# Will this change to a Trainium2 kernel pass its check?

The kernel runs 3 model parts in a row (whispd, granmoe, helium) on the 8 cores of one Trainium2 chip. It is written with Tile and Bass and kept as a source tree under src/, which a build step joins into one file. The check builds it, runs it in the instruction-level simulator with the race detector on, and compares the outputs with a reference. The source before the change passes.

## The change

~~~diff
--- a/src/common/stream.py
+++ b/src/common/stream.py
@@ -1,6 +1,6 @@
 RING = 8
 class Load:
-    def __init__(self, name, dst, src, after=(), ahead=5):
+    def __init__(self, name, dst, src, after=(), ahead=RING):
         self.name, self.dst, self.src, self.after, self.ahead = name, dst, src, after, ahead
 def slot(k, i):
     return k.sem(f"stream.{i % RING}")
--- a/src/granmoe/experts.py
+++ b/src/granmoe/experts.py
@@ -52,6 +52,7 @@
 def emit(k, index):
     order = tokens.ORDER
     products(k, 0, order, index)
+    fold.expert(k, 1, index)
     hidden(k, 0)
     for e in range(1, EXPERTS):
         products(k, e, order[:4], index)
--- a/src/granmoe/loads.py
+++ b/src/granmoe/loads.py
@@ -1,9 +1,12 @@
+from src.common.exchange import WITHIN
 from src.common.stream import Load
 from src.granmoe.config import BLOCKS, EXPERTS
+from src.whispd.handover import ARRIVED
 def vectors(k):
     gain = k.ins["granmoe_g_m"]
     rows = [(k.t.moe_gain_in[:, s : s + n], gain[f : f + 128 * n].rearrange("(p c) -> p c", c=n)) for s, f, n in BLOCKS]
     return rows + [(k.t.gates[:], k.ins["granmoe_gates"][:, :])]
+GATES = {"wu0.2": (("heads2", WITHIN), ("heads2.left", WITHIN)), "wu1.0": (("y0", ARRIVED),)}
 def block(slot):
     return slot // 2 * 2
 def weights(k):
@@ -16,6 +19,7 @@
                 out += [Load(f"{short}{e}.{s + c}", dst[:, s + c : s + c + 2, :], rows[:, c : c + 2, :]) for c in range(0, n, 2)]
         rows, dst = k.ins["granmoe_w_down"][e].rearrange("(p c) n -> p c n", c=4), getattr(k.t, f"wd{e}")
         out += [Load(f"wd{e}.{c}", dst[:, c, :], rows[:, c, :]) for c in range(4)]
-    first = next(i for i, load in enumerate(out) if load.name.startswith("wg1"))
-    return out[:first], out[first:]
+    for load in out:
+        load.after = GATES.get(load.name, ())
+    return out
 
--- a/src/schedule.py
+++ b/src/schedule.py
@@ -10,8 +10,7 @@
 from src.whispd import biases, cross_attn, cross_kv, cross_q, handover, loads, mlp, norms, out_proj, qkv, self_attn
 NORM = 18
 def emit(k):
-    early, late = granmoe_loads.weights(k)
-    every = loads.weights(k) + early + helium_loads.caches(k) + late + helium_loads.weights(k)
+    every = loads.weights(k) + granmoe_loads.weights(k) + helium_loads.caches(k) + helium_loads.weights(k)
     index = {load.name: i for i, load in enumerate(every)}
     enter(k, every)
     whispd(k, index)
@@ -107,7 +106,6 @@
     mlp.seed(k)
     warm.spin(k, 36, bank=3)
     granmoe_tokens.gain(k)
-    fold.expert(k, 0, index)
     consts.emit_folds(k)
     cache.rotation(k)
     out_proj.project(k, "heads2", index, "wco", t.mix_all2)
@@ -120,13 +118,11 @@
     tables.logs(k)
     mlp.down(k, index)
     handover.scatter(k)
-    fold.expert(k, 1, index)
+    fold.expert(k, 0, index)
     handover.emit(k)
 def granmoe(k, index):
     cache.zeros(k)
     exchange.blank_elsewhere(k, k.t.y0_rest, k.t.y1, k.t.y2)
-    for n in range(3):
-        cache.keys(k, n, index)
     granmoe_tokens.turned(k)
     granmoe_tokens.factor(k)
     tables.silu(k)
@@ -135,9 +131,11 @@
     combine.part(k)
 def helium(k, index):
     tables.logs(k)
-    warm.spin(k, 16, bank=3)
     combine.scatter_helium(k)
+    cache.keys(k, 0, index)
+    cache.keys(k, 1, index)
     combine.gather_helium(k)
+    cache.keys(k, 2, index)
     warm.spin(k, 16, bank=4)
     helium_tokens.emit(k)
     combine.scattered(k)
--- a/src/whispd/loads.py
+++ b/src/whispd/loads.py
@@ -1,4 +1,5 @@
-from src.common.stream import Load
+from src.common.exchange import WITHIN
+from src.common.stream import RING, Load
 from src.common.vectors import as_row, by_partition
 from src.whispd import config as c
 GAINS = {"g_a": c.GAIN_A, "b_a": c.BIAS_A, "g_c": c.GAIN_C, "b_c": c.BIAS_C, "g_m": c.GAIN_M, "b_m": c.BIAS_M}
@@ -19,14 +20,18 @@
     return [vector(k, v) for v in GROUPS[name]]
 def below_x(k):
     return [(k.t.x[96:97, i, :], as_row(k.ins["whispd_b_o"][:])) for i in range(2)]
-def _rows(k, dst, name, pieces=1):
+def _rows(k, dst, name, pieces=1, aheads=(), after=()):
     w, src, n = getattr(k.t, dst), k.ins["whispd_" + name].rearrange("(p c) n -> p c n", c=6), 6 // pieces
-    return [Load(f"{dst}.{i}", w[:, n * i : n * i + n, :], src[:, n * i : n * i + n, :], ahead=6 if pieces == 6 else 5) for i in range(pieces)]
+    out = [Load(f"{dst}.{i}", w[:, n * i : n * i + n, :], src[:, n * i : n * i + n, :]) for i in range(pieces)]
+    for load, ahead in zip(out, aheads):
+        load.ahead = ahead
+    out[0].after = after
+    return out
 def weights(k):
     mem = k.ins["whispd_mem"].rearrange("(p i) d -> p i d", p=128)
     mem = [Load(f"mem.{a}", k.t.mem[:, a:b, :], mem[:, a:b, :]) for a, b in ((0, 1), (1, 3), (3, 6))]
     down = k.ins["whispd_w_down"].rearrange("(m p) n -> p m n", p=128)
-    down = [Load(f"wdown.{m}", k.t.wdown[:, m, :], down[:, m, :], ahead=6) for m in range(6)]
+    down = [Load(f"wdown.{m}", k.t.wdown[:, m, :], down[:, m, :], ahead=3 if m < 3 else RING) for m in range(6)]
     return [
         Load("x", k.t.x[0:96], k.ins["whispd_x"].rearrange("(p r) d -> r p d", p=2)),
         mem[0],
@@ -38,9 +43,9 @@
         *_rows(k, "wv", "w_v"),
         mem[2],
         *_rows(k, "wo", "w_o", 6),
-        *_rows(k, "wcq", "w_cq"),
-        *_rows(k, "wco", "w_co", 6),
-        *_rows(k, "wup", "w_up", 6),
+        *_rows(k, "wcq", "w_cq", after=(("heads", WITHIN), ("heads.left", WITHIN))),
+        *_rows(k, "wco", "w_co", 6, (5,) * 6),
+        *_rows(k, "wup", "w_up", 6, (5, 5, 5, 5, 3, 3)),
         *down,
     ]
 
~~~

## Review

The diff changes Load.ahead, Load.after and the order of expert folds and cache.keys. src/common/stream.py is the first file of the diff: how do ahead and after turn into waits, and how are the eight stream semaphores shared?

~~~text
$ cat -n src/common/stream.py | sed -n '1,70p'
1	RING = 8
2	class Load:
3	    def __init__(self, name, dst, src, after=(), ahead=5):
4	        self.name, self.dst, self.src, self.after, self.ahead = name, dst, src, after, ahead
5	def slot(k, i):
6	    return k.sem(f"stream.{i % RING}")
7	def complete(k, engine, i):
8	    engine.wait_ge(slot(k, i), 16 * (i // RING + 1))
9	def issue(k, loads, first=0, end=None):
10	    for i, load in list(enumerate(loads))[first:end]:
11	        for name, count in load.after:
12	            k.sp.wait_ge(k.sem(name), count)
13	        for before in sorted({i - load.ahead, i - RING}):
14	            if before >= 0:
15	                complete(k, k.sp, before)
16	        k.sp.dma_start(out=load.dst, in_=load.src).then_inc(slot(k, i), 16)
17	def need(k, engine, index, name):
18	    complete(k, engine, index[name])
~~~

The diff moves fold.expert and cache.keys calls in src/schedule.py. Lines 1 to 80 of that file: in what order do the stages run?

~~~text
$ cat -n src/schedule.py | sed -n '1,80p'
1	from src.common import consts, exchange, stream, tables, vectors, warm
2	from src.common.order import wait
3	from src.granmoe import combine, experts, fold
4	from src.granmoe import loads as granmoe_loads
5	from src.granmoe import tokens as granmoe_tokens
6	from src.helium import attend, cache, output
7	from src.helium import loads as helium_loads
8	from src.helium import qkv as helium_qkv
9	from src.helium import tokens as helium_tokens
10	from src.whispd import biases, cross_attn, cross_kv, cross_q, handover, loads, mlp, norms, out_proj, qkv, self_attn
11	NORM = 18
12	def emit(k):
13	    early, late = granmoe_loads.weights(k)
14	    every = loads.weights(k) + early + helium_loads.caches(k) + late + helium_loads.weights(k)
15	    index = {load.name: i for i, load in enumerate(every)}
16	    enter(k, every)
17	    whispd(k, index)
18	    granmoe(k, index)
19	    helium(k, index)
20	    settle(k)
21	def enter(k, every):
22	    stream.issue(k, every, 0, 1)
23	    vectors.fetch(k, k.sp, "gain", loads.group(k, "gain"))
24	    stream.issue(k, every, 1)
25	    tables.logs(k)
26	    k.locate()
27	    vectors.fetch(k, k.pool, "keys", loads.group(k, "keys"))
28	    consts.emit(k)
29	    consts.below_keys(k, 0, 3)
30	    vectors.fetch(k, k.pool, "values", loads.group(k, "values"))
31	    vectors.fetch(k, k.pool, "out", loads.below_x(k))
32	    exchange.meet(k)
33	    for name in ("cross", "mlp"):
34	        vectors.fetch(k, k.pool, name, loads.group(k, name))
35	    vectors.fetch(k, k.pool, "granmoe", granmoe_loads.vectors(k))
36	    vectors.fetch(k, k.pool, "helium", helium_loads.vectors(k))
37	def whispd(k, index):
38	    self_attention(k, index)
39	    cross_attention(k, index)
40	    feed_forward(k, index)
41	def self_attention(k, index):
42	    t = k.t
43	    wait(k, k.pe, ("consts.pool", 1), ("consts.dve", 2))
44	    warm.spin(k, 30, bank=3)
45	    norms.statistics(k, index)
46	    norms.normalize(k)
47	    cross_kv.turned(k, 0, index)
48	    cross_kv.lifted(k, 0)
49	    norms.first_gains(k)
50	    qkv.seed(k)
51	    biases.keys(k)
52	    norms.turn_in(k)
53	    cross_kv.product_keys(k, 0, index)
54	    cross_kv.keys_copied(k, 0)
55	    consts.below_keys(k, 3, 8)
56	    cross_kv.product_values(k, 0, index)
57	    cross_kv.values_copied(k, 0)
58	    qkv.queries(k, index)
59	    qkv.keys(k, index)
60	    cross_kv.turned(k, 1, index)
61	    cross_kv.lifted(k, 1)
62	    self_attn.scores(k)
63	    self_attn.maxima(k)
64	    consts.below_keys(k, 8, 12)
65	    qkv.values(k, index)
66	    self_attn.rows(k)
67	    biases.values(k)
68	    self_attn.shift(k)
69	    self_attn.mix(k)
70	    cross_kv.product_keys(k, 1, index)
71	    self_attn.turned(k)
72	    cross_kv.keys_copied(k, 1)
73	    out_proj.gather(k, "heads", t.mix_t, t.mix_all, ("self.dve", 7))
74	    source_tiles(k, index)
75	    out_proj.project(k, "heads", index, "wo", t.mix_all)
76	def source_tiles(k, index):
77	    for i in range(1, 4):
78	        cross_kv.turned(k, i + 1, index)
79	        cross_kv.lifted(k, i + 1)
80	        if i > 1:
~~~

The diff adds fold.expert(k, 1, index) after products of expert 0 in emit of src/granmoe/experts.py. In that file: which loads and tiles do products, hidden and emit use, and in what order?

~~~text
$ cat -n src/granmoe/experts.py | sed -n '1,75p'
1	from src.common import exchange
2	from src.common.kinds import FN, MUL
3	from src.common.matmul import chain
4	from src.common.order import wait
5	from src.common.stream import need
6	from src.common.transpose import turn
7	from src.granmoe import fold, tokens
8	from src.granmoe.config import EXPERTS
9	from src.granmoe.loads import block
10	def products(k, e, slots, index):
11	    t, ring, order = k.t, e % 2, tokens.ORDER
12	    seen = {(w, block(slot)) for w in ("wg", "wu") for slot in order[: order.index(slots[0])]}
13	    for slot in slots:
14	        if e == 0:
15	            wait(k, k.pe, ("cache.copied", 1), ("cache.copied_dve", 2))
16	            tokens.ready(k, k.pe, slot)
17	        if slot == 0:
18	            wait(k, k.pe, ("moe.fd", 4 * e + 4))
19	        for w, bank, done, used in (("wg", 4, "moe.g", "moe.silu"), ("wu", 6, "moe.u", "moe.hid")):
20	            if slot == order[0] and e >= 2:
21	                wait(k, k.pe, (used, e - 1))
22	            if (w, block(slot)) not in seen:
23	                need(k, k.pe, index, f"{w}{e}.{block(slot)}")
24	                seen.add((w, block(slot)))
25	            last = k.pe.matmul(k.ps[bank + ring][:, :], lhsT=t.h_m[:, slot, :], rhs=getattr(t, f"{w}{e}")[:, slot, :], start=slot == order[0], stop=slot == order[-1], skip_group_check=True)
26	            if slot == order[-1]:
27	                last.then_inc(k.sem(done), 1)
28	def hidden(k, e):
29	    t, ring = k.t, e % 2
30	    wait(k, k.act, ("moe.g", e + 1), ("moe.hid", max(e - 1, 0)), ("moe.rs", 2))
31	    k.act.activation(out=t.silu[:, ring, :], in_=k.ps[4 + ring][:, :], func=FN.Silu, scale=t.moe_rstd[:, 0:1]).then_inc(k.sem("moe.silu"), 1)
32	    wait(k, k.dve, ("moe.u", e + 1), ("moe.silu", e + 1), ("moe.t", max(e - 1, 0)), ("moe.gated", 1))
33	    k.dve.scalar_tensor_tensor(out=t.hidden[:, ring, :], in0=k.ps[6 + ring][:, :], scalar=t.gated[:, e : e + 1], in1=t.silu[:, ring, :], op0=MUL, op1=MUL).then_inc(k.sem("moe.hid"), 1)
34	def turned(k, e):
35	    t, ring = k.t, e % 2
36	    wait(k, k.pe, ("moe.hid", e + 1), ("moe.hid_t", max(e - 1, 0)))
37	    turn(k.pe, [(k.pb[2 + ring][:, 128 * c : 128 * c + 128], t.hidden[:, ring, c:512:4]) for c in range(4)], t.ident).then_inc(k.sem("moe.t"), 1)
38	    wait(k, k.dve, ("moe.t", e + 1))
39	    if e == 0:
40	        exchange.left(k, k.dve, *((name, exchange.WITHIN) for name in ("slices", "heads", "heads2")))
41	    k.dve.tensor_copy(out=t.hidden_t[:, ring], in_=k.pb[2 + ring][:, 0:512].rearrange("f (c t) -> f c t", c=4)).then_inc(k.sem("moe.hid_t"), 1)
42	def down(k, e, index):
43	    t = k.t
44	    wait(k, k.pe, ("moe.hid_t", e + 1))
45	    for n in (0, 1):
46	        for c in range(4):
47	            if n == 0:
48	                need(k, k.pe, index, f"wd{e}.{c}")
49	            last = chain(k.pe, k.ps[n][:, :], [(t.hidden_t[:, e % 2, c, :], getattr(t, f"wd{e}")[:, c, 512 * n : 512 * n + 512])], opens=e == 0 and c == 0)
50	        if e == EXPERTS - 1:
51	            last.then_inc(k.sem("moe.y"), 1)
52	def emit(k, index):
53	    order = tokens.ORDER
54	    products(k, 0, order, index)
55	    hidden(k, 0)
56	    for e in range(1, EXPERTS):
57	        products(k, e, order[:4], index)
58	        turned(k, e - 1)
59	        if e < 3:
60	            fold.expert(k, e + 1, index)
61	        products(k, e, order[4:], index)
62	        hidden(k, e)
63	        down(k, e - 1, index)
64	    turned(k, EXPERTS - 1)
65	    down(k, EXPERTS - 1, index)
~~~

In stream.py lines 13 to 16 ahead throttles the sp queue. In experts.py line 15 the tensor engine waits for cache.copied 1 and cache.copied_dve 2 before expert 0, while the diff moves cache.keys into helium, behind that wait. From the diff's cache.keys: does src/helium/cache.py make these increments in keys?

~~~text
$ cat -n src/helium/cache.py | sed -n '1,60p'
1	from src.common.kinds import ADD, FREE, MUL
2	from src.common.order import wait
3	from src.common.stream import need
4	from src.common.transpose import turn
5	from src.helium.config import E
6	GROUP = 8
7	def zeros(k):
8	    wait(k, k.pool, ("mlp.down", 2))
9	    for i, (tensor, value) in enumerate(((k.t.q_sparse, 0.0), (k.t.ones_all, 1.0))):
10	        wait(k, k.pool, ("cache.zero", i))
11	        k.pool.memset(tensor[:], value).then_inc(k.sem("cache.zero"), 1)
12	def rotation(k):
13	    t, dve, d = k.t, k.dve, k.sem("rot.dve")
14	    even, odd = slice(0, 127, 2), slice(1, 128, 2)
15	    wait(k, dve, ("vec.helium", 80))
16	    dve.tensor_copy(out=t.hel_gain[:], in_=t.hel_gain_in[:]).then_inc(d, 1)
17	    dve.tensor_reduce(out=t.turn_by[:, 0:1], in_=t.ident[:, even], axis=FREE, op=ADD).then_inc(d, 1)
18	    dve.tensor_copy(out=t.turn_by[:, 3:4], in_=t.cos_in[:]).then_inc(d, 1)
19	    dve.wait_ge(d, 3)
20	    dve.tensor_scalar(out=t.turn_by[:, 1:2], in0=t.turn_by[:, 0:1], scalar1=2.0, scalar2=-1.0, op0=MUL, op1=ADD).then_inc(d, 1)
21	    dve.wait_ge(d, 4)
22	    dve.tensor_tensor(out=t.turn_by[:, 2:3], in0=t.turn_by[:, 1:2], in1=t.sin_in[:], op=MUL).then_inc(d, 1)
23	    dve.tensor_scalar(out=t.turned_cos[:], in0=t.ident[:], scalar1=t.turn_by[:, 3:4], scalar2=None, op0=MUL).then_inc(d, 1)
24	    dve.wait_ge(d, 6)
25	    for out, src in ((even, odd), (odd, even)):
26	        dve.scalar_tensor_tensor(out=t.turn_all[:, out], in0=t.ident[:, src], scalar=t.turn_by[:, 2:3], in1=t.turned_cos[:, out], op0=MUL, op1=ADD).then_inc(d, 1)
27	def keys(k, n, index):
28	    t, bank = k.t, k.pb[5 + n]
29	    need(k, k.pe, index, f"k_cache.{n}")
30	    turn(k.pe, [(bank[:, E * i : E * i + E], t.k_cache[:, GROUP * n + i, :]) for i in range(GROUP)], t.ident).then_inc(k.sem("cache.turned"), 1)
31	    engine = k.act if n == 1 else k.dve
32	    wait(k, engine, ("cache.turned", n + 1), ("mlp.down", 2))
33	    copy = engine.copy if n == 1 else engine.tensor_copy
34	    copy(out=t.keys_t[:, GROUP * n : GROUP * n + GROUP, 0:E], in_=bank[:, :].rearrange("e (b s) -> e b s", b=GROUP)).then_inc(k.sem("cache.copied" if n == 1 else "cache.copied_dve"), 1)
~~~

From experts.py line 15: which lines of src increment or wait for cache.copied and cache.copied_dve, and which lines call into the cache module, so that it can be seen whether another writer could satisfy the waits before the moved calls?

~~~text
$ grep -rnE 'cache\.|cache import|copied' src
src/schedule.py:54:    cross_kv.keys_copied(k, 0)
src/schedule.py:57:    cross_kv.values_copied(k, 0)
src/schedule.py:72:    cross_kv.keys_copied(k, 1)
src/schedule.py:82:            cross_kv.keys_copied(k, i)
src/schedule.py:84:        cross_kv.values_copied(k, i)
src/schedule.py:97:    cross_kv.keys_copied(k, 4)
src/schedule.py:98:    cross_kv.keys_copied(k, 5)
src/schedule.py:99:    cross_kv.values_copied(k, 4)
src/schedule.py:101:    cross_kv.values_copied(k, 5)
src/schedule.py:112:    cache.rotation(k)
src/schedule.py:126:    cache.zeros(k)
src/schedule.py:129:        cache.keys(k, n, index)
src/whispd/cross_kv.py:39:def keys_copied(k, i):
src/whispd/cross_kv.py:42:def values_copied(k, i):
src/granmoe/experts.py:15:            wait(k, k.pe, ("cache.copied", 1), ("cache.copied_dve", 2))
src/helium/tokens.py:22:    wait(k, k.pe, ("hel.act", 1), ("cache.zero", 2))
src/helium/cache.py:10:        wait(k, k.pool, ("cache.zero", i))
src/helium/cache.py:11:        k.pool.memset(tensor[:], value).then_inc(k.sem("cache.zero"), 1)
src/helium/cache.py:29:    need(k, k.pe, index, f"k_cache.{n}")
src/helium/cache.py:30:    turn(k.pe, [(bank[:, E * i : E * i + E], t.k_cache[:, GROUP * n + i, :]) for i in range(GROUP)], t.ident).then_inc(k.sem("cache.turned"), 1)
src/helium/cache.py:32:    wait(k, engine, ("cache.turned", n + 1), ("mlp.down", 2))
src/helium/cache.py:34:    copy(out=t.keys_t[:, GROUP * n : GROUP * n + GROUP, 0:E], in_=bank[:, :].rearrange("e (b s) -> e b s", b=GROUP)).then_inc(k.sem("cache.copied" if n == 1 else "cache.copied_dve"), 1)
src/helium/loads.py:15:        out += [Load(f"{name}_cache.{n}", dst[:, 8 * n : 8 * n + 8, :], src[:, 8 * n : 8 * n + 8, :], READ_OUT) for n in range(3)]
src/helium/attend.py:43:        need(k, k.pe, index, f"v_cache.{n}")
src/helium/qkv.py:38:    wait(k, pe, ("hel.dve", 3), ("rot.dve", 8), ("cache.copied_dve", 2), ("cache.copied", 1))
src/helium/qkv.py:41:    wait(k, k.dve, ("hel.pe", 5), ("cache.zero", 1))
~~~

The schedule printed so far stops at line 80, ahead of all its hunks but the first. Lines 81 to 160 of src/schedule.py: in what order do the calls up to experts.emit stand?

~~~text
$ cat -n src/schedule.py | sed -n '81,160p'
81	            cross_kv.product_keys(k, i, index)
82	            cross_kv.keys_copied(k, i)
83	        cross_kv.product_values(k, i, index)
84	        cross_kv.values_copied(k, i)
85	    cross_kv.turned(k, 5, index)
86	    cross_kv.lifted(k, 5)
87	    cross_kv.piece(k, 0)
88	    out_proj.seed_x(k, index)
89	    cross_q.seed(k)
90	    norms.other_gains(k)
91	def cross_attention(k, index):
92	    t = k.t
93	    cross_kv.product_keys(k, 4, index)
94	    cross_kv.product_values(k, 4, index)
95	    cross_kv.product_keys(k, 5, index)
96	    norms.before_cross(k)
97	    cross_kv.keys_copied(k, 4)
98	    cross_kv.keys_copied(k, 5)
99	    cross_kv.values_copied(k, 4)
100	    cross_kv.product_values(k, 5, index)
101	    cross_kv.values_copied(k, 5)
102	    cross_q.emit(k, index)
103	    cross_kv.piece(k, 1)
104	    cross_attn.emit(k, lambda: out_proj.seed_bias(k))
105	    cross_attn.finish(k)
106	    out_proj.gather(k, "heads2", t.mix_t2, t.mix_all2, ("cross.mix_t", 1))
107	    mlp.seed(k)
108	    warm.spin(k, 36, bank=3)
109	    granmoe_tokens.gain(k)
110	    fold.expert(k, 0, index)
111	    consts.emit_folds(k)
112	    cache.rotation(k)
113	    out_proj.project(k, "heads2", index, "wco", t.mix_all2)
114	def feed_forward(k, index):
115	    warm.spin(k, NORM, bank=3)
116	    norms.before_mlp(k)
117	    tables.gelu(k)
118	    mlp.up(k, index)
119	    mlp.quarter(k)
120	    tables.logs(k)
121	    mlp.down(k, index)
122	    handover.scatter(k)
123	    fold.expert(k, 1, index)
124	    handover.emit(k)
125	def granmoe(k, index):
126	    cache.zeros(k)
127	    exchange.blank_elsewhere(k, k.t.y0_rest, k.t.y1, k.t.y2)
128	    for n in range(3):
129	        cache.keys(k, n, index)
130	    granmoe_tokens.turned(k)
131	    granmoe_tokens.factor(k)
132	    tables.silu(k)
133	    granmoe_tokens.eighth(k)
134	    experts.emit(k, index)
135	    combine.part(k)
136	def helium(k, index):
137	    tables.logs(k)
138	    warm.spin(k, 16, bank=3)
139	    combine.scatter_helium(k)
140	    combine.gather_helium(k)
141	    warm.spin(k, 16, bank=4)
142	    helium_tokens.emit(k)
143	    combine.scattered(k)
144	    helium_qkv.project(k, index)
145	    helium_qkv.rotate(k)
146	    attend.scores(k)
147	    attend.soft(k)
148	    attend.turned(k)
149	    attend.mix(k, index)
150	    combine.output(k)
151	    output.residual(k)
152	    warm.spin(k, 12, bank=7)
153	    output.emit(k, index)
154	def settle(k):
155	    exchange.landed(k, k.pool, "meet")
156	    within = exchange.WITHIN
157	    sent = {"meet": 16, "heads": within, "kv.in0": 16, "kv.in1": 16, "heads2": within, "slices": within, "x2_in": 16, "x2": 16, "y1_in": 16, "mix_h": 16, "y1": 8}
158	    exchange.left(k, k.pool, *sent.items())
159	    exchange.left_by_some(k, "y0", 2 * within, handover.READERS)
160	    exchange.left_by_some(k, "y0_rest", 8, handover.OTHERS)
~~~

The grep's literal names show the increments in cache.py line 34 and the waits in experts.py line 15 and helium/qkv.py line 38, with keys called in schedule.py line 129. The diff also adds imports of WITHIN, RING and ARRIVED: are those names defined, and could the imports form a loop?

~~~text
$ grep -rnE 'ARRIVED|^WITHIN|^RING|^(from|import) .*(exchange|handover|loads|granmoe)' src
src/main.py:5:from src.granmoe import config as granmoe
src/main.py:6:from src.granmoe import plan as granmoe_plan
src/schedule.py:1:from src.common import consts, exchange, stream, tables, vectors, warm
src/schedule.py:3:from src.granmoe import combine, experts, fold
src/schedule.py:4:from src.granmoe import loads as granmoe_loads
src/schedule.py:5:from src.granmoe import tokens as granmoe_tokens
src/schedule.py:7:from src.helium import loads as helium_loads
src/schedule.py:10:from src.whispd import biases, cross_attn, cross_kv, cross_q, handover, loads, mlp, norms, out_proj, qkv, self_attn
src/common/stream.py:1:RING = 8
src/common/exchange.py:4:WITHIN = 4 * EACH
src/whispd/cross_attn.py:2:from src.common import exchange, softmax, warm
src/whispd/cross_attn.py:11:RING = 2
src/whispd/cross_kv.py:1:from src.common import exchange
src/whispd/handover.py:1:from src.common import exchange, warm
src/whispd/handover.py:8:ARRIVED = exchange.EACH * len(READERS)
src/whispd/mlp.py:1:from src.common import exchange
src/whispd/out_proj.py:1:from src.common import exchange
src/granmoe/tokens.py:1:from src.common import exchange
src/granmoe/tokens.py:5:from src.granmoe.config import CHUNKS, D, EPS
src/granmoe/tokens.py:6:from src.whispd.handover import ARRIVED
src/granmoe/tokens.py:15:    exchange.landed(k, k.pe, "y0", ARRIVED)
src/granmoe/tokens.py:45:    exchange.landed(k, k.pool, "y0", ARRIVED)
src/granmoe/experts.py:1:from src.common import exchange
src/granmoe/experts.py:7:from src.granmoe import fold, tokens
src/granmoe/experts.py:8:from src.granmoe.config import EXPERTS
src/granmoe/experts.py:9:from src.granmoe.loads import block
src/granmoe/fold.py:4:from src.granmoe.loads import block
src/granmoe/loads.py:2:from src.granmoe.config import BLOCKS, EXPERTS
src/granmoe/combine.py:1:from src.common import exchange
src/granmoe/combine.py:5:from src.granmoe.config import FACTOR
src/helium/tokens.py:1:from src.common import exchange
src/helium/output.py:1:from src.common import exchange
src/helium/plan.py:3:from src.granmoe import plan as before
src/helium/attend.py:1:from src.common import exchange, softmax
~~~

The wait in experts.py line 15 goes through wait from src/common/order.py. The lines of that file: does wait emit a plain engine wait for each pair, or can it skip or alter one?

~~~text
$ grep -rnE . src/common/order.py
1:def wait(k, engine, *conditions):
2:    for name, count in conditions:
3:        engine.wait_ge(k.sem(name), count)
~~~

Literal names do not exclude computed ones or a direct count change. From the semaphore names built at run time and the clears or sets of semaphores in the whole of src: can another line, apart from cache.py line 34, raise cache.copied?

~~~text
$ grep -rnE 'sem\((f"|[a-z])|def sem|sem_clear|sem_set|\.clear\(|sem_inc|tile_critical|priority|TileContext' src
src/main.py:18:        with tc.tile_critical(name="stack", no_gpsimd_drain=True):
src/common/stream.py:6:    return k.sem(f"stream.{i % RING}")
src/common/stream.py:12:            k.sp.wait_ge(k.sem(name), count)
src/common/order.py:3:        engine.wait_ge(k.sem(name), count)
src/common/routes.py:12:        out_ap=out, in_ap=src, remote_sem=k.sem(name), local_sem=k.sem(name + ".left"),
src/common/vectors.py:3:        engine.dma_start(out=out, in_=src).then_inc(k.sem(f"vec.{group}"), 16)
src/common/exchange.py:9:    return k.pool.remote_dma_broadcast_einops(out, src, k.sem(name), k.sem(name + ".left"), repeat=pattern, sizes=sizes or None)
src/common/exchange.py:11:    return k.pool.remote_dma_broadcast_einops(out, src, k.sem(name), k.sem(name + ".left"), rearrange=pattern, sizes=sizes or None)
src/common/exchange.py:31:    engine.wait_ge(k.sem(name), count)
src/common/exchange.py:34:        engine.wait_ge(k.sem(name + ".left"), count)
src/common/context.py:11:    def sem(self, name):
src/common/prenorm.py:6:    t, d = k.t, k.sem(name + ".dve")
src/common/prenorm.py:15:    t, a = k.t, k.sem(name + ".act")
src/common/prenorm.py:21:    t, d = k.t, k.sem(name + ".dve")
src/common/prenorm.py:23:        k.dve.wait_ge(k.sem(name + ".act"), 2 * i + 2)
src/common/prenorm.py:28:    t, d = k.t, k.sem(name + ".dve")
src/common/prenorm.py:30:    k.dve.wait_ge(k.sem(name + ".act"), 2)
src/common/prenorm.py:34:    k.act.activation(out=t.xn[:, 0, first:768], in_=two, func=FN.Identity, scale=t.ln_rstd[:, 0:1], bias=t.ln_shift[:, 0:1]).then_inc(k.sem(name + ".act"), 1)
src/common/prenorm.py:43:                last.then_inc(k.sem(name + ".pe"), 1)
src/common/prenorm.py:44:    k.dve.wait_ge(k.sem(name + ".pe"), 1)
src/common/prenorm.py:47:        k.dve.tensor_scalar(out=out[:, c, :], in0=src, scalar1=gain[:, c : c + 1], scalar2=bias[:, c : c + 1], op0=MUL, op1=ADD).then_inc(k.sem(name + ".lo"), 1)
src/common/prenorm.py:48:    k.act.wait_ge(k.sem(name + ".pe"), 2)
src/common/prenorm.py:51:        k.act.activation(out=out[:, c, :], in_=src, func=FN.Identity, scale=gain[:, c : c + 1], bias=bias[:, c : c + 1]).then_inc(k.sem(name + ".hi"), 1)
src/common/prenorm.py:58:    engine.wait_ge(k.sem(name + (".lo" if c < 3 else ".hi")), c % 3 + 1)
src/whispd/out_proj.py:27:        chain(k.pe, k.ps[bank][0:ROWS, 0 : hi - lo], [(mixed[:, j, :], w[:, j, lo:hi]) for j in range(6)]).then_inc(k.sem(name + ".pe"), 1)
src/granmoe/experts.py:27:                last.then_inc(k.sem(done), 1)
~~~

The names joined from strings in these lines take the suffixes .left, .dve, .act, .pe, .lo and .hi or the prefixes vec. and stream., none of which makes cache.copied. The names in the imports exist, but RING is set in two files. From the join the diff depends on: does src/build.py keep module namespaces apart?

~~~text
$ cat -n src/build.py | sed -n '1,75p'
1	"""Joins the modules under src/ into the graded kernel file: python src/build.py [output file].
2	
3	The modules import each other as usual, by full path: "from src.common.arena import place", "from src.common import arena".
4	The walk starts at src/main.py. In the joined file each module's top-level names get the module's path as a prefix, so two
5	modules may use the same name. Not supported: "import *", imports of src modules inside a function, look-ups of a
6	module's names by string (globals(), getattr on a module), assignments to another module's names.
7	"""
8	import ast
9	import json
10	import sys
11	from pathlib import Path
12	
13	SRC = Path(__file__).resolve().parent
14	NAME = (SRC / "NAME").read_text().strip()
15	FUNCS = (ast.FunctionDef, ast.AsyncFunctionDef, ast.Lambda)
16	COMPS = (ast.ListComp, ast.SetComp, ast.DictComp, ast.GeneratorExp)
17	
18	
19	def path_of(module):
20	    return SRC.parent / (module.replace(".", "/") + ".py")
21	
22	
23	def bound(nodes):
24	    """Names that these statements bind in their own scope."""
25	    out, todo = set(), list(nodes)
26	    while todo:
27	        n = todo.pop()
28	        if isinstance(n, (ast.FunctionDef, ast.AsyncFunctionDef, ast.ClassDef)):
29	            out.add(n.name)
30	        elif isinstance(n, (ast.Import, ast.ImportFrom)):
31	            out |= {(a.asname or a.name).split(".")[0] for a in n.names}
32	        elif isinstance(n, COMPS):
33	            todo += [x for x in ast.walk(n) if isinstance(x, ast.NamedExpr)]
34	        elif not isinstance(n, ast.Lambda):
35	            if isinstance(n, ast.Name) and not isinstance(n.ctx, ast.Load):
36	                out.add(n.id)
37	            if isinstance(n, (ast.ExceptHandler, ast.MatchAs, ast.MatchStar)) and n.name:
38	                out.add(n.name)
39	            todo += ast.iter_child_nodes(n)
40	    return out
41	
42	
43	class Module:
44	    def __init__(self, name):
45	        self.name, self.text = name, path_of(name).read_text()
46	        self.tree = ast.parse(self.text, str(path_of(name)))
47	        self.prefix = "" if name == "src.main" else name.removeprefix("src.").replace(".", "_") + "__"
48	        self.names, self.modules, self.drop, self.edits, self.strong, self.futures = {}, {}, [], [], set(), []
49	        for n in ast.walk(self.tree):
50	            ours = isinstance(n, ast.ImportFrom) and (n.level or (n.module or "").split(".")[0] == "src")
51	            ours = ours or isinstance(n, ast.Import) and any(a.name.split(".")[0] == "src" for a in n.names)
52	            if ours and (n not in self.tree.body or getattr(n, "level", 0)):
53	                sys.exit(f"{path_of(name)}:{n.lineno}: import src modules at the top of the file, by full path")
54	            if ours:
55	                self.drop.append(n)
56	                for a in n.names:
57	                    if isinstance(n, ast.Import):
58	                        if not a.asname:
59	                            sys.exit(f"{path_of(name)}:{n.lineno}: write 'import {a.name} as x'")
60	                        self.modules[a.asname] = a.name
61	                    elif path_of(f"{n.module}.{a.name}").exists():
62	                        self.modules[a.asname or a.name] = f"{n.module}.{a.name}"
63	                    else:
64	                        self.names[a.asname or a.name] = (n.module, a.name, n.lineno)
65	            elif isinstance(n, ast.ImportFrom) and n.module == "__future__":
66	                self.drop.append(n)
67	        self.own = bound(n for n in self.tree.body if n not in self.drop)
68	        self.imports = list(dict.fromkeys([m for m, _, _ in self.names.values()] + list(self.modules.values())))
69	
70	    def resolve(self, name, at):
71	        if name in self.own:
72	            return self.name, self.prefix + name
73	        if name not in self.names:
74	            sys.exit(f"{at}: {self.name} has no name {name}")
75	        module, there, line = self.names[name]
~~~

src/main.py line 18 opens a tile_critical named stack. From that line: is schedule.emit run inside it?

~~~text
$ cat -n src/main.py | sed -n '1,40p'
1	from src import schedule
2	from src.common import arena
3	from src.common import plan as shared
4	from src.common.context import Context
5	from src.granmoe import config as granmoe
6	from src.granmoe import plan as granmoe_plan
7	from src.helium import config as helium
8	from src.helium import plan as helium_plan
9	from src.whispd import config as whispd
10	from src.whispd import plan as whispd_plan
11	def input_shard_spec():
12	    return {**whispd.SPEC, **granmoe.SPEC, **helium.SPEC}
13	def tile_stack_whispd_granmoe_helium_kernel(tc, ins, outs):
14	    nc = tc.nc
15	    slab, banks = arena.slab(nc)
16	    with slab, banks as psum:
17	        k = Context(tc, ins, psum, shared.PLACES + whispd_plan.PLACES + granmoe_plan.PLACES + helium_plan.PLACES)
18	        with tc.tile_critical(name="stack", no_gpsimd_drain=True):
19	            schedule.emit(k)
20	        y0, y1, y2 = outs
21	        nc.sync.dma_start(out=y2[:, :], in_=k.t.y2[:].rearrange("b r c -> b (r c)"))
22	        nc.scalar.dma_start(out=y0[0:128, :], in_=k.t.y0[:])
23	        nc.sync.dma_start(out=y1[:, :], in_=k.t.y1[:])
24	        nc.scalar.dma_start(out=y0[128:192, :], in_=k.t.y0_rest[:])
~~~

The lines behind k.sem, which the grep placed at src/common/context.py line 11: does sem return one semaphore per name?

~~~text
$ cat -n src/common/context.py | sed -n '1,40p'
1	from types import SimpleNamespace
2	from src.common import arena
3	class Context:
4	    def __init__(self, tc, ins, psum, placings):
5	        nc = self.nc = tc.nc
6	        self.tc, self.ins = tc, ins
7	        self.pe, self.act, self.dve, self.pool, self.sp = nc.tensor, nc.scalar, nc.vector, nc.gpsimd, nc.sync
8	        self.t = arena.place(nc, placings)
9	        self.ps, self.pb = arena.banks(psum)
10	        self._sems = {}
11	    def sem(self, name):
12	        if name not in self._sems:
13	            self._sems[name] = self.tc.alloc_semaphore(name, fresh=True)
14	        return self._sems[name]
15	    def locate(self):
16	        pe = self.pe.partition_id()
17	        self.at = SimpleNamespace(
18	            pe_rows=self.pe.snap(pe // 4 * 96),
19	            pe_half=self.pe.snap(pe // 4 * 768),
20	            pe_mask=self.pe.snap(96 - pe // 4 * 96),
21	            pe_column=self.pe.snap(pe % 4 * 256),
22	        )
~~~

build.py gives top-level names a module prefix, so the two RING values stay apart. main.py lines 18 and 19 run schedule.emit in one critical block, and context.py lines 11 to 14 keep one semaphore per name. The imports show no loop back into granmoe/loads.py. The deciding point is the wait in experts.py line 15. Does that wait close a cycle, or does something else stop the kernel first?

## Verdict

1. The change moves the three cache.keys calls from granmoe (schedule.py lines 128-129) into helium, behind experts.emit at line 134. It also reorders loads and folds and alters ahead and after.
2. products in experts.py line 15, for expert 0, still makes the tensor engine wait for cache.copied 1 and cache.copied_dve 2; order.py line 3 emits them as plain wait_ge.
3. The literal increments found are in cache.py line 34: cache.copied for n = 1, cache.copied_dve for n = 0 and 2. Names built at run time have other prefixes or suffixes. Both counts thus need all three keys calls.
4. Before, their turns (cache.py line 30) preceded products on the tensor engine. Now they follow it on that engine, and each copy waits for cache.turned n + 1 (line 32). The tensor engine waits for copies whose source it has yet to produce: a cycle, whatever the DMA timing. Context.sem (context.py lines 11-14) gives one semaphore per name.
5. Still open, and weighed as secondary: sharing of banks 5 to 7 (cache.py line 28) with expert products in banks 4 to 7 (experts.py lines 19 and 25), the memory under granmoe weights now loaded earlier behind the GATES waits, the ahead values, the loads the moved folds need. These could race or block too, but the cycle in step 4 stops expert 0 in any case.
6. Names and imports: RING in two files is prefixed apart, and ARRIVED and WITHIN exist, so a refusal is unlikely. The outcome is a deadlock.

Forecast: deadlock.

## The check

~~~text
tile_stack_whispd_granmoe_helium.py: 46 modules, 1630 lines
E   concourse.bass_interp.DeadlockException: Deadlock detected!
Core 0 deadlocked waiting for Sem204 (cache.copied), sem=0 is_ge 1 in I-21203
Core 0 deadlocked waiting for Sem213 (moe.part), sem=0 is_ge 2 in I-21513
Core 0 deadlocked waiting for Sem206 (moe.g), sem=0 is_ge 1 in I-21267
Core 0 deadlocked waiting for Sem207 (moe.u), sem=0 is_ge 1 in I-21271
Core 0 deadlocked waiting for Sem118 (x2), sem=0 is_ge 16 in I-444
(cores stuck: [0, 1, 2, 3, 4, 5, 6, 7]; every core's waits and its program are in check.log)
1 failed
~~~

## Finding the cause

The check names cache.copied stuck at 0 and moe.g behind it, as the cycle of experts.py line 15 predicts. Removing that wait leaves cache.keys after the experts with banks 5 to 7. From schedule.py lines 139 and 140: what do the combine stages around the moved calls put on the tensor, vector and scalar engines?

~~~text
$ cat -n src/granmoe/combine.py | sed -n '1,70p'
1	from src.common import exchange
2	from src.common.kinds import ADD, MUL
3	from src.common.matmul import chain
4	from src.common.order import wait
5	from src.granmoe.config import FACTOR
6	def part(k):
7	    t = k.t
8	    for n in (0, 1):
9	        wait(k, k.dve, ("moe.y", n + 1), ("moe.eighth", 2))
10	        cols = slice(512 * n, 512 * n + 512)
11	        k.dve.scalar_tensor_tensor(out=t.part_m[:, cols], in0=k.ps[n][:, :], scalar=FACTOR, in1=t.eighth[:, cols], op0=MUL, op1=ADD).then_inc(k.sem("moe.part"), 1)
12	def scatter_helium(k):
13	    wait(k, k.pool, ("moe.part", 2))
14	    exchange.scatter(k, "x2_in", k.t.x2_in[:], k.t.part_m[1:49:2, :], "R (S i) c -> S (R i) c")
15	def gather_helium(k):
16	    t = k.t
17	    exchange.landed(k, k.pe, "x2_in")
18	    wait(k, k.pe, ("moe.part", 2))
19	    for n in (0, 1):
20	        chain(k.pe, k.ps[n][0:3, :], [(t.fold3[:], t.x2_in[:, 512 * n : 512 * n + 512])], opens=True).then_inc(k.sem("x2.pe"), 1)
21	    wait(k, k.act, ("x2.pe", 1))
22	    k.act.copy(out=t.x2_own[:, 0:512], in_=k.ps[0][0:3, :]).then_inc(k.sem("x2.act"), 1)
23	    wait(k, k.dve, ("x2.pe", 2))
24	    k.dve.tensor_copy(out=t.x2_own[:, 512:1024], in_=k.ps[1][0:3, :]).then_inc(k.sem("x2.dve"), 1)
25	    wait(k, k.pool, ("x2.act", 1), ("x2.dve", 1))
26	    exchange.gather(k, "x2", t.x2[:], t.x2_own[:], "R i c -> S (R i) c")
27	def scattered(k):
28	    exchange.landed(k, k.pool, "x2")
29	    exchange.scatter(k, "y1_in", k.t.y1_in[:], k.t.part_m[:], "R (S i) c -> S (R i) c")
30	def output(k):
31	    t = k.t
32	    exchange.landed(k, k.pe, "y1_in")
33	    wait(k, k.pe, ("x2.act", 1), ("x2.dve", 1))
34	    for n in (0, 1):
35	        chain(k.pe, k.ps[n][0:16, :], [(t.fold16[:], t.y1_in[:, 512 * n : 512 * n + 512])], opens=True).then_inc(k.sem("y1.pe"), 1)
36	    for n in (0, 1):
37	        wait(k, k.act, ("y1.pe", n + 1))
38	        k.act.copy(out=t.y1_own[:, 512 * n : 512 * n + 512], in_=k.ps[n][0:16, :]).then_inc(k.sem("y1.act"), 1)
39	    wait(k, k.pool, ("y1.act", 2))
40	    exchange.to_root(k, "y1", lambda rank: (t.y1[16 * rank : 16 * rank + 16], t.y1_own[:]))
~~~

schedule.py line 142 emits helium_tokens after the moved calls, and helium/qkv.py line 38 is where the copies are waited for. In src/helium/tokens.py: which banks do its products write, and after which waits?

~~~text
$ cat -n src/helium/tokens.py | sed -n '1,60p'
1	from src.common import exchange
2	from src.common.kinds import FN, MUL
3	from src.common.matmul import chain
4	from src.common.order import wait
5	from src.common.transpose import turn
6	from src.helium.config import B, CHUNKS, EPS
7	def emit(k):
8	    t = k.t
9	    exchange.landed(k, k.pe, "x2")
10	    turn(k.pe, [(k.pb[2][:, B * c : B * c + B], t.x2[:, c:1024:CHUNKS]) for c in range(CHUNKS)], t.ident).then_inc(k.sem("hel.pe"), 1)
11	    wait(k, k.dve, ("hel.pe", 1))
12	    x = k.pb[2][:, 0 : CHUNKS * B].rearrange("p (c b) -> p c b", c=CHUNKS)
13	    wait(k, k.dve, ("rot.dve", 1))
14	    for h in range(2):
15	        some = slice(CHUNKS * h, CHUNKS * h + CHUNKS)
16	        gain = t.hel_gain[:, some].rearrange("p (c o) -> p c o", o=1).broadcast_to([128, CHUNKS, B])
17	        k.dve.tensor_tensor(out=t.h_h[:, some, :], in0=x, in1=gain, op=MUL).then_inc(k.sem("hel.dve"), 1)
18	    wait(k, k.act, ("hel.dve", 2))
19	    k.act.activation(out=t.squares[:], in_=k.pb[2][:, 0 : CHUNKS * B], func=FN.Square).then_inc(k.sem("hel.act"), 1)
20	def factor(k):
21	    t = k.t
22	    wait(k, k.pe, ("hel.act", 1), ("cache.zero", 2))
23	    out = k.ps[3][:, 0:B]
24	    chain(k.pe, out, [(t.ones_all[:], t.squares[:, B * c : B * c + B]) for c in range(CHUNKS)], opens=True).then_inc(k.sem("hel.pe"), 1)
25	    wait(k, k.act, ("hel.pe", 2))
26	    k.act.activation(out=t.hel_rstd[:], in_=out, func=FN.Ln, scale=1.0 / (128 * CHUNKS), bias=EPS).then_inc(k.sem("hel.act"), 1)
27	    wait(k, k.act, ("hel.act", 2))
28	    k.act.activation(out=t.hel_rstd[:], in_=t.hel_rstd[:], func=FN.Exp, scale=-0.5).then_inc(k.sem("hel.act"), 1)
~~~

From the wait in helium/qkv.py line 38: which banks do project and rotate write and after which waits, so that it can be seen whether the copies of banks 5 to 7 are ordered before these products once experts.py line 15 goes?

~~~text
$ cat -n src/helium/qkv.py | sed -n '1,60p'
1	from src.common.kinds import FN, MUL
2	from src.common.matmul import chain
3	from src.common.order import wait
4	from src.common.stream import need
5	from src.helium import tokens
6	from src.helium.config import B, CHUNKS, E, G, SCALE, STEP
7	def _slots(k, first, products):
8	    last = None
9	    for s in range(first, first + CHUNKS):
10	        for n, (out, w, at) in enumerate(products):
11	            last = k.pe.matmul(out, lhsT=w[:, s, at : at + E], rhs=k.t.h_h[:, s, :], start=s == 0 and n == 0, stop=s == 2 * CHUNKS - 1, skip_group_check=True)
12	    return last
13	def project(k, index):
14	    t, pe, ps = k.t, k.pe, k.ps
15	    heads = [(ps[4][:, 0:B], t.wq_h, 0), (ps[4][:, B : 2 * B], t.wq_h, E), (ps[4][:, 2 * B : 3 * B], t.wk_h, 0)]
16	    for name in (*(f"wq_h.{i}" for i in range(4)), "wk_h.0", "wk_h.1"):
17	        need(k, pe, index, name)
18	    wait(k, pe, ("hel.dve", 1))
19	    _slots(k, 0, heads)
20	    tokens.factor(k)
21	    wait(k, pe, ("hel.dve", 2))
22	    _slots(k, CHUNKS, heads).then_inc(k.sem("hel.pe"), 1)
23	    for i in range(2):
24	        need(k, pe, index, f"wv_h.{i}")
25	    for first in (0, CHUNKS):
26	        last = _slots(k, first, [(ps[5][:, 0:B], t.wv_h, 0)])
27	    last.then_inc(k.sem("hel.pe"), 1)
28	    wait(k, k.dve, ("hel.pe", 3), ("hel.act", 3))
29	    wide = t.hel_rstd[:].rearrange("p (o b) -> p o b", o=1).broadcast_to([128, G + 1, B])
30	    three = lambda ap: ap.rearrange("p (n b) -> p n b", b=B)
31	    k.dve.tensor_tensor(out=three(t.qk_t[:]), in0=three(ps[4][:, 0 : 3 * B]), in1=wide, op=MUL).then_inc(k.sem("hel.dve"), 1)
32	    wait(k, k.dve, ("hel.pe", 4))
33	    k.dve.tensor_tensor(out=t.v_t[:], in0=ps[5][:, 0:B], in1=t.hel_rstd[:], op=MUL).then_inc(k.sem("hel.dve"), 1)
34	def sparse(tensor):
35	    return tensor[:].rearrange("p (b x) -> p b x", x=STEP)[:, :, 0:33:32]
36	def rotate(k):
37	    t, pe = k.t, k.pe
38	    wait(k, pe, ("hel.dve", 3), ("rot.dve", 8), ("cache.copied_dve", 2), ("cache.copied", 1))
39	    chain(pe, k.ps[6][:, 0 : G * B], [(t.turn_all[:], t.qk_t[:, 0 : G * B])], opens=True).then_inc(k.sem("hel.pe"), 1)
40	    chain(pe, k.ps[7][:, 0:B], [(t.turn_all[:], t.qk_t[:, G * B : 3 * B])], opens=True).then_inc(k.sem("hel.pe"), 1)
41	    wait(k, k.dve, ("hel.pe", 5), ("cache.zero", 1))
42	    queries = k.ps[6][:, 0 : G * B].rearrange("e (g b) -> e b g", g=G)
43	    k.dve.tensor_scalar(out=sparse(t.q_sparse), in0=queries, scalar1=SCALE, scalar2=None, op0=MUL).then_inc(k.sem("hel.dve"), 1)
44	    wait(k, k.act, ("hel.pe", 6))
45	    k.act.copy(out=t.keys_t[:, :, E], in_=k.ps[7][:, 0:B]).then_inc(k.sem("hel.act"), 1)
~~~

The memory under the moved reads and copies is still undecided. From cache.py lines 30 and 34, which read k_cache and write keys_t: where are these tiles and the experts' tiles placed?

~~~text
$ grep -rnE 'k_cache|keys_t\b|wd[0-9]|wg[0-9]|wu[0-9]|READ_OUT|"h_m"|"hidden|"silu"' src
src/granmoe/plan.py:15:    ("h_m", [128, 6, 128], BF16),
src/granmoe/plan.py:17:    ("silu", [128, 2, 512], F32),
src/granmoe/plan.py:18:    ("hidden", [128, 2, 512], BF16),
src/granmoe/plan.py:23:    ("hidden_t", [128, 2, 4, 128], BF16),
src/granmoe/loads.py:9:GATES = {"wu0.2": (("heads2", WITHIN), ("heads2.left", WITHIN)), "wu1.0": (("y0", ARRIVED),)}
src/helium/plan.py:9:    ("k_cache", [128, 24, 128], BF16),
src/helium/plan.py:12:    ("keys_t", [128, 24, 130], BF16),
src/helium/cache.py:29:    need(k, k.pe, index, f"k_cache.{n}")
src/helium/cache.py:30:    turn(k.pe, [(bank[:, E * i : E * i + E], t.k_cache[:, GROUP * n + i, :]) for i in range(GROUP)], t.ident).then_inc(k.sem("cache.turned"), 1)
src/helium/cache.py:34:    copy(out=t.keys_t[:, GROUP * n : GROUP * n + GROUP, 0:E], in_=bank[:, :].rearrange("e (b s) -> e b s", b=GROUP)).then_inc(k.sem("cache.copied" if n == 1 else "cache.copied_dve"), 1)
src/helium/loads.py:2:READ_OUT = (("kv.pv", 6),)
src/helium/loads.py:3:READ_OUT2 = (("cq.pe", 1), ("heads2.pe", 2))
src/helium/loads.py:15:        out += [Load(f"{name}_cache.{n}", dst[:, 8 * n : 8 * n + 8, :], src[:, 8 * n : 8 * n + 8, :], READ_OUT) for n in range(3)]
src/helium/loads.py:25:            out.append(Load(f"w{name}_h.{i}", dst[:, h, c : c + n, :], src[:, h, c : c + n, :], READ_OUT))
src/helium/loads.py:26:    after, src = (*READ_OUT2, ("x2", 16)), k.ins["helium_w_o"].rearrange("(j p) n -> p j n", p=128)
src/helium/attend.py:12:    chain(k.pe, out, [(t.q_sparse[:, PAIRS * b : PAIRS * b + PAIRS], t.keys_t[:, b, 0:KEYS]) for b in range(B)], opens=True).then_inc(k.sem("hel.pe"), 1)
src/helium/qkv.py:45:    k.act.copy(out=t.keys_t[:, :, E], in_=k.ps[7][:, 0:B]).then_inc(k.sem("hel.act"), 1)
~~~

From schedule.py line 110 and the hunk in experts.py: on which engine does fold.expert work, and what do moe.fd and its load waits demand in the new order?

~~~text
$ cat -n src/granmoe/fold.py | sed -n '1,50p'
1	from src.common.kinds import ADD, FN, MUL
2	from src.common.order import wait
3	from src.common.stream import need
4	from src.granmoe.loads import block
5	REPEAT = 6
6	def expert(k, e, index):
7	    t = k.t
8	    for m, w in enumerate(("wg", "wu")):
9	        rows = getattr(t, f"{w}{e}")
10	        need(k, k.act, index, f"{w}{e}.{block(REPEAT)}")
11	        need(k, k.dve, index, f"{w}{e}.{block(0)}")
12	        for c in (0, 1):
13	            n = 4 * e + 2 * m + c
14	            gain = lambda slot: t.moe_gain[:, slot : slot + 1]
15	            wait(k, k.act, ("moe.fd", max(n - 1, 0)), ("moe.gain", 1))
16	            k.act.activation(out=t.repeat[:, n % 2, :], in_=rows[:, REPEAT + c, :], func=FN.Copy, scale=gain(REPEAT + c)).then_inc(k.sem("moe.fa"), 1)
17	            wait(k, k.dve, ("moe.fa", n + 1), ("moe.gain", 1))
18	            k.dve.scalar_tensor_tensor(out=rows[:, c, :], in0=rows[:, c, :], scalar=gain(c), in1=t.repeat[:, n % 2, :], op0=MUL, op1=ADD).then_inc(k.sem("moe.fd"), 1)
~~~

In helium/qkv.py the wv_h products of line 26 write bank 5 before the copy wait of line 38; whether the wait for hel.dve 1 in line 18 already orders them behind the copy of keys 0 is open. The tiles stand in the two plan files. From helium/plan.py lines 9 and 12: where do k_cache and keys_t lie?

~~~text
$ cat -n src/helium/plan.py | sed -n '1,70p'
1	from src.common.arena import lay
2	from src.common.kinds import BF16, F32
3	from src.granmoe import plan as before
4	from src.whispd import plan as whispd
5	STREAM, _ = lay("stream", 0, [
6	    ("wq_h", [128, 16, 256], BF16),
7	    ("wk_h", [128, 16, 128], BF16),
8	    ("wv_h", [128, 16, 128], BF16),
9	    ("k_cache", [128, 24, 128], BF16),
10	    ("v_cache", [128, 24, 128], BF16),
11	    ("woh", [128, 16, 256], BF16),
12	    ("keys_t", [128, 24, 130], BF16),
13	    ("q_sparse", [128, 1560], BF16),
14	    ("x2_in", [24, 1024], BF16),
15	    ("x2", [24, 1024], BF16),
16	    ("mix_ht", [128, 2, 24], BF16),
17	    ("mix_hall", [128, 16, 24], BF16),
18	    ("y_t", [128, 2, 24], BF16),
19	    ("y_own", [24, 256], BF16),
20	    ("y2", [24, 8, 256], BF16),
21	])
22	CONSTS, _ = lay("consts", before.CONSTS_END, [
23	    ("hel_gain_in", [128, 16], BF16),
24	    ("hel_gain", [128, 16], F32),
25	    ("cos_in", [128, 1], BF16),
26	    ("sin_in", [128, 1], BF16),
27	    ("turn_by", [128, 4], F32),
28	    ("turned_cos", [128, 128], BF16),
29	    ("turn_all", [128, 128], BF16),
30	])
31	LOW, LOW_END = lay("state", before.LOW_END, [
32	    ("h_h", [128, 16, 24], BF16),
33	    ("squares", [128, 192], BF16),
34	    ("hel_rstd", [128, 24], F32),
35	    ("qk_t", [128, 72], BF16),
36	    ("v_t", [128, 24], BF16),
37	    ("v_new", [24, 128], BF16),
38	    ("hel_max", [64, 1], F32),
39	    ("hel_sum", [64, 1], F32),
40	    ("weights", [64, 129], F32),
41	    ("shares", [64, 129], BF16),
42	    ("shares_t", [128, 24, 2], BF16),
43	    ("newest", [64, 24], BF16),
44	    ("newest_t", [24, 24, 2], BF16),
45	    ("ones_all", [128, 128], BF16),
46	])
47	assert LOW_END <= whispd.AT["keys_c"]
48	PLACES = STREAM + CONSTS + LOW
~~~

The expert tiles are in granmoe/plan.py, as the grep shows from line 15. In that plan: in which lists do its tiles stand, while the moved calls keep k_cache and keys_t in use until after the experts?

~~~text
$ cat -n src/granmoe/plan.py | sed -n '1,70p'
1	from src.common.arena import lay
2	from src.common.kinds import BF16, F32
3	from src.whispd import plan as before
4	EXPERTS, _ = lay("experts", 0, [(f"{n}{e}", [128, 4, 1024] if n == "wd" else [128, 8, 512], BF16) for e in range(4) for n in ("wg", "wu", "wd")])
5	CONSTS, CONSTS_END = lay("consts", before.CONSTS_END, [
6	    ("moe_gain_in", [128, 8], BF16),
7	    ("moe_gain", [128, 8], F32),
8	    ("gates", [128, 4], BF16),
9	    ("gated", [128, 4], F32),
10	    ("moe_squares", [128, 2], F32),
11	    ("moe_sum", [128, 1], F32),
12	    ("moe_rstd", [128, 1], F32),
13	])
14	LOW, LOW_END = lay("state", 0, [
15	    ("h_m", [128, 6, 128], BF16),
16	    ("eighth", [128, 1024], BF16),
17	    ("silu", [128, 2, 512], F32),
18	    ("hidden", [128, 2, 512], BF16),
19	    ("scratch", [128, 768], BF16),
20	])
21	assert LOW_END <= before.AT["keys_c"]
22	HIGH, HIGH_END = lay("state", before.AT["keys_c"], [
23	    ("hidden_t", [128, 2, 4, 128], BF16),
24	    ("part_m", [128, 1024], BF16),
25	    ("y1_own", [16, 1024], BF16),
26	])
27	assert HIGH_END <= before.AT["keys_c"] + 7680
28	FAR, FAR_END = lay("state", before.AT["values_c"], [
29	    ("y1_in", [128, 1024], BF16),
30	    ("y1", [128, 1024], BF16),
31	    ("x2_own", [3, 1024], BF16),
32	])
33	assert FAR_END <= before.AT["mem_t"] + 1536
34	FOLD, _ = lay("state", before.STATE_END, [("repeat", [128, 2, 512], BF16)])
35	PLACES = EXPERTS + CONSTS + LOW + HIGH + FAR + FOLD
~~~

Bank 5 also depends on whether hel.dve at 1 implies that an earlier copy of the vector engine is complete. From the own-engine waits of cache.py line 19: what do the docs say of the order in which one engine completes instructions?

~~~text
$ grep -rnE '(same engine|in.order|own engine|program order|pipelin)' docs
(library or docs, not printed)
~~~

The plans give k_cache and keys_t separate bytes of the stream list, apart from the experts list; how the regions lie was not shown. The wait of experts.py line 15 may also have guarded banks and state. From tokens.ready in line 16: what does src/granmoe/tokens.py wait for?

~~~text
$ cat -n src/granmoe/tokens.py | sed -n '1,70p'
1	from src.common import exchange
2	from src.common.kinds import ADD, FN, MUL
3	from src.common.order import wait
4	from src.common.transpose import turn
5	from src.granmoe.config import CHUNKS, D, EPS
6	from src.whispd.handover import ARRIVED
7	ORDER = (0, 1, 3, 2, 4, 5)
8	def ready(k, engine, slot):
9	    wait(k, engine, ("moe.lo", max(slot, 1)) if slot < 3 else ("moe.hi", slot - 2))
10	def gain(k):
11	    wait(k, k.dve, ("vec.granmoe", 64))
12	    k.dve.tensor_copy(out=k.t.moe_gain[:], in_=k.t.moe_gain_in[:]).then_inc(k.sem("moe.gain"), 1)
13	def turned(k):
14	    t = k.t
15	    exchange.landed(k, k.pe, "y0", ARRIVED)
16	    wait(k, k.pe, ("hand.act", 1), ("hand.dve", 1))
17	    for part in (0, 1):
18	        blocks = []
19	        for i, (first, step) in enumerate(CHUNKS[3 * part : 3 * part + 3]):
20	            blocks.append((k.pb[2 + part][:, 128 * i : 128 * i + 128], t.y0[:, first : first + 127 * step + 1 : step]))
21	        turn(k.pe, blocks, t.ident).then_inc(k.sem("moe.turned"), 1)
22	    wait(k, k.dve, ("moe.turned", 1), ("moe.gain", 1))
23	    twice = k.pb[2][:, 0:256].rearrange("p (s t) -> p s t", s=2)
24	    k.dve.tensor_copy(out=t.h_m[:, 0:2, :], in_=twice).then_inc(k.sem("moe.lo"), 1)
25	    k.dve.tensor_scalar(out=t.h_m[:, 2, :], in0=k.pb[2][:, 256:384], scalar1=t.moe_gain[:, 2:3], scalar2=None, op0=MUL).then_inc(k.sem("moe.lo"), 1)
26	    wait(k, k.act, ("moe.turned", 2), ("moe.gain", 1))
27	    for slot in (3, 4, 5):
28	        src = k.pb[3][:, 128 * (slot - 3) : 128 * (slot - 3) + 128]
29	        k.act.activation(out=t.h_m[:, slot, :], in_=src, func=FN.Copy, scale=t.moe_gain[:, slot : slot + 1]).then_inc(k.sem("moe.hi"), 1)
30	def factor(k):
31	    t = k.t
32	    k.act.activation(out=t.scratch[:], in_=t.y0[:], func=FN.Square, accum_out=t.moe_squares[:, 0:1]).then_inc(k.sem("moe.sq"), 1)
33	    twice = t.y0[:, 0:256]
34	    k.dve.scalar_tensor_tensor(out=t.hidden[:, 0, 0:256], in0=twice, scalar=1.0, in1=twice, op0=MUL, op1=MUL, accum_out=t.moe_squares[:, 1:2]).then_inc(k.sem("moe.st"), 1)
35	    wait(k, k.dve, ("moe.sq", 1), ("moe.st", 1))
36	    k.dve.tensor_tensor(out=t.moe_sum[:], in0=t.moe_squares[:, 0:1], in1=t.moe_squares[:, 1:2], op=ADD).then_inc(k.sem("moe.st"), 1)
37	    wait(k, k.act, ("moe.st", 2))
38	    k.act.activation(out=t.moe_rstd[:], in_=t.moe_sum[:], func=FN.Ln, scale=1.0 / D, bias=EPS).then_inc(k.sem("moe.rs"), 1)
39	    wait(k, k.act, ("moe.rs", 1))
40	    k.act.activation(out=t.moe_rstd[:], in_=t.moe_rstd[:], func=FN.Exp, scale=-0.5).then_inc(k.sem("moe.rs"), 1)
41	    wait(k, k.dve, ("moe.rs", 2))
42	    k.dve.tensor_scalar(out=t.gated[:], in0=t.gates[:], scalar1=t.moe_rstd[:, 0:1], scalar2=None, op0=MUL).then_inc(k.sem("moe.gated"), 1)
43	def eighth(k):
44	    t = k.t
45	    exchange.landed(k, k.pool, "y0", ARRIVED)
46	    for i, (lo, n) in enumerate(((0, 768), (768, 256))):
47	        wait(k, k.pool, ("moe.eighth", i))
48	        k.pool.tensor_scalar(out=t.eighth[:, lo : lo + n], in0=t.y0[:, 0:n], scalar1=0.125, scalar2=None, op0=MUL).then_inc(k.sem("moe.eighth"), 1)
~~~

The moved copies carried waits for mlp.down 2 on the vector and scalar engines, cache.py line 32. In src/whispd/mlp.py: which banks do up and down use, which engines read them, and what does mlp.down count?

~~~text
$ cat -n src/whispd/mlp.py | sed -n '1,80p'
1	from src.common import exchange
2	from src.common.kinds import ADD, FN
3	from src.common.matmul import chain, row
4	from src.common.order import wait
5	from src.common.prenorm import ORDER, ready
6	from src.common.stream import need
7	from src.whispd.config import B_DOWN, B_UP, ROWS
8	from src.whispd.out_proj import HALVES
9	def seed(k):
10	    t = k.t
11	    for m in range(6):
12	        row(k.pe, _hidden(k, m), t.rows[0:1, B_UP + 128 * m : B_UP + 128 * m + 128], t.ones[0:1, 0:96], opens=m % 3 == 0)
13	    for bank, lo, hi in HALVES:
14	        row(k.pe, k.ps[6 + bank][0:ROWS, 0 : hi - lo], t.quarter[0:1, 0:96], t.rows[0:1, B_DOWN + lo : B_DOWN + hi], opens=True)
15	def _hidden(k, m):
16	    return k.ps[4 + m // 3][:, m % 3 * 96 : m % 3 * 96 + 96]
17	def up(k, index):
18	    t = k.t
19	    for i in range(6):
20	        need(k, k.pe, index, f"wup.{i}")
21	    for m in range(6):
22	        for c in ORDER:
23	            if m == 0:
24	                ready(k, k.pe, "ln_m", c)
25	            last = chain(k.pe, _hidden(k, m), [(t.wup[:, c, 128 * m : 128 * m + 128], t.h_t[:, c, 0:96])])
26	        if m % 3 == 2:
27	            last.then_inc(k.sem("mlp.up"), 1)
28	    exchange.left(k, k.act, *((f"kv.in{n}", 2 * exchange.EACH) for n in (0, 1)))
29	    for i in range(2):
30	        wait(k, k.act, ("mlp.up", i + 1))
31	        k.act.activation(out=t.hid_t[:, 3 * i : 3 * i + 3, :], in_=k.ps[4 + i][:, 0:288].rearrange("f (m q) -> f m q", m=3), func=FN.Gelu_apprx_tanh).then_inc(k.sem("mlp.act"), 1)
32	def quarter(k):
33	    wait(k, k.act, ("ln_m.dve", 5), ("ln_m.act", 3))
34	    for bank, lo, hi in HALVES:
35	        k.act.mul(k.t.quarter_x[:, lo:hi], k.ps[bank][0:ROWS, 0 : hi - lo], 0.25).then_inc(k.sem("mlp.quarter"), 1)
36	def down(k, index):
37	    t = k.t
38	    for i in range(6):
39	        need(k, k.pe, index, f"wdown.{i}")
40	    for bank, lo, hi in HALVES:
41	        for m in range(6):
42	            wait(k, k.pe, ("mlp.act", m // 3 + 1))
43	            last = chain(k.pe, k.ps[6 + bank][0:ROWS, 0 : hi - lo], [(t.hid_t[:, m, :], t.wdown[:, m, lo:hi])])
44	        last.then_inc(k.sem("mlp.down"), 1)
45	    for bank, lo, hi in HALVES:
46	        wait(k, k.dve, ("mlp.down", bank + 1), ("mlp.quarter", bank + 1))
47	        k.dve.tensor_tensor(out=t.part[:, lo:hi], in0=k.ps[6 + bank][0:ROWS, 0 : hi - lo], in1=t.quarter_x[:, lo:hi], op=ADD).then_inc(k.sem("mlp.part"), 1)
~~~

tokens.py line 9 keeps moe.lo and moe.hi as waits ahead of expert 0, and mlp.py line 47 reads banks 6 and 7 on the vector engine, whose h_m copies come later in its order. Does the kernel finish without the early wait, with bank 5 guarded at its next writer?

The run stops with all eight cores stuck; the waits printed for core 0 include cache.copied at 0, needing 1. In src/granmoe/experts.py line 15 the tensor engine waits for cache.copied 1 and cache.copied_dve 2 ahead of expert 0. These come from src/helium/cache.py line 34, behind turns on the same tensor engine (line 30). The change moved the cache.keys calls from granmoe to helium in schedule.py, behind experts.emit, so the turns can never run. moe.g, moe.u and moe.part stay at 0 after it. The wait protected banks 5 to 7 while experts followed the copies, and has no purpose there now. The next product in bank 5 is that of wv_h in src/helium/qkv.py line 26, before the copy wait of line 38. Whether the wait for hel.dve 1 in line 18 is enough there is left open, so a wait for the vector copies is added as a precaution.

~~~diff
--- a/src/granmoe/experts.py
+++ b/src/granmoe/experts.py
@@ -12,7 +12,6 @@
     seen = {(w, block(slot)) for w in ("wg", "wu") for slot in order[: order.index(slots[0])]}
     for slot in slots:
         if e == 0:
-            wait(k, k.pe, ("cache.copied", 1), ("cache.copied_dve", 2))
             tokens.ready(k, k.pe, slot)
         if slot == 0:
             wait(k, k.pe, ("moe.fd", 4 * e + 4))
--- a/src/helium/qkv.py
+++ b/src/helium/qkv.py
@@ -18,7 +18,7 @@
     wait(k, pe, ("hel.dve", 1))
     _slots(k, 0, heads)
     tokens.factor(k)
-    wait(k, pe, ("hel.dve", 2))
+    wait(k, pe, ("hel.dve", 2), ("cache.copied_dve", 2))
     _slots(k, CHUNKS, heads).then_inc(k.sem("hel.pe"), 1)
     for i in range(2):
         need(k, pe, index, f"wv_h.{i}")
~~~

The deadlock should be gone and the check likely passes: expert products no longer wait for later turns, the turns follow the last moe.hid wait, and bank 5 is released before the wv_h products. The remaining risk is the new load order and its bytes, whose region bases were not read.

~~~text
tile_stack_whispd_granmoe_helium.py: 46 modules, 1629 lines
Relative error of output 0 in the simulator: 4.685e-03
Relative error of output 1 in the simulator: 5.063e-03
Relative error of output 2 in the simulator: 6.052e-03
1 passed
~~~

The fix was run again with one part left out at a time (lines of the changed kernel):
- src/granmoe/experts.py:15: needed; without it: E   concourse.bass_interp.DeadlockException: Deadlock detected!
- src/helium/qkv.py:21: not needed, the check passes without it.

What is left of the fix, which passes:

~~~diff
--- a/src/granmoe/experts.py
+++ b/src/granmoe/experts.py
@@ -12,7 +12,6 @@
     seen = {(w, block(slot)) for w in ("wg", "wu") for slot in order[: order.index(slots[0])]}
     for slot in slots:
         if e == 0:
-            wait(k, k.pe, ("cache.copied", 1), ("cache.copied_dve", 2))
             tokens.ready(k, k.pe, slot)
         if slot == 0:
             wait(k, k.pe, ("moe.fd", 4 * e + 4))
~~~

## Why

In src/granmoe/experts.py line 15 the tensor engine waited for cache.copied 1 and cache.copied_dve 2 ahead of expert 0. The change to src/schedule.py moved cache.keys behind experts.emit, so the turns that feed those copies (src/helium/cache.py lines 30 to 34) stood behind the wait on the same engine. The run left all eight cores stuck, with cache.copied at 0 in the waits printed for core 0. The kernel passed without line 15 and deadlocked when that line was restored; the wait added in src/helium/qkv.py was not needed, since the check passed without it. In these runs the tensor engine's waits for the cache.keys copies held where the turns came earlier in its order, and deadlocked where a wait stood ahead of them.

Read before the verdict: src/common/stream.py:1-70, src/schedule.py:1-80, src/granmoe/experts.py:1-75, src/helium/cache.py:1-60, src/schedule.py:81-160, src/build.py:1-75, src/main.py:1-40, src/common/context.py:1-40.
